# Will this change to a Trainium2 kernel pass its check?

The kernel runs 3 model parts in a row (dino, conformer, roberta) on the 8 cores of one Trainium2 chip. It is written with Tile and Bass and kept as a source tree under src/, which a build step joins into one file. The check builds it, runs it in the instruction-level simulator with the race detector on, and compares the outputs with a reference. The source before the change passes.

## The change

~~~diff
--- a/src/roberta/ffn.py
+++ b/src/roberta/ffn.py
@@ -16,14 +16,15 @@
         k, w = self.k, self.k.w[self.layer, "w_up"]
         w_of = lambda kk, j: w(kk, P * chunks[j], P)
         return Columns(self.nc, dst, per, w_of, lambda kk: k.y_T[:, kk, half(X)], KD)
-    def up_first(self, X):
+    def up_first(self, X, part):
         k = self.k
-        self._begin()
-        for b in range(4):
-            self.ps["up", X, b] = k.bank([P, 4, P])
-        dst = [self.ps["up", X, c // 4][:, c % 4, :] for c in range(KF)]
-        self.hidden = self._hidden(X, dst, range(KF), 4)
-        k.last_pe = self.hidden.by_k(*range(4))
+        if not part:
+            self._begin()
+            for b in range(4):
+                self.ps["up", X, b] = k.bank([P, 4, P])
+            dst = [self.ps["up", X, c // 4][:, c % 4, :] for c in range(KF)]
+            self.hidden = self._hidden(X, dst, range(KF), 4)
+        k.last_pe = self.hidden.by_k(2 * part, 2 * part + 1)
     def up_second(self, X, b):
         self.k.last_pe = self.hidden.rest(range(4, KD), range(4 * b, 4 * b + 4))
     def gelu_four(self, X, b, i):
--- a/src/roberta/guard.py
+++ b/src/roberta/guard.py
@@ -55,33 +55,38 @@
         order = k.banks.free
         k.banks.free = order[::-1]
         with tc.If(self.flag[X] > 0):
-            heads = k.areas["acts"].tile([P, KF, T], BF16, "hT")
-            keys, queries = (heads[0:DH, H * i : H * (i + 1), :] for i in range(2))
-            for what, to, tokens in ((KEYS, keys, slice(0, T)), (QUERIES, queries, half(X))):
-                for par in range(2):
-                    rows = self.sources[what][DH * par : DH * (par + 1), :, tokens]
-                    nc.vector.tensor_copy(to[:, par::2, tokens], rows)
-            s, turned, out = k.bank([P, T]), k.bank([P, KO, P], BF16), k.bank([P, DH])
+            sums, turned = k.bank([P, 512]), k.bank([P, KO, P], BF16)
+            s, out = sums[:, 0:T], sums[:, T : T + DH]
             tile = lambda name, *shape: k.areas["small"].tile([P, *shape], BF16, f"x_{name}", bufs=1)[:]
-            prob, probT, mix = tile("prob", T), tile("probT", 2, P), tile("mix", H, DH)
-            with tc.For_i(0, H) as h:
-                of_head = lambda x: x[:, bass.ds(h, 1), :].rearrange("p o t -> p (o t)")
-                nc.tensor.matmul(s[:], of_head(queries)[:, half(X)], of_head(keys), start=True, stop=True)
-                soft = RowSoftmax(nc, k.areas["small"], s[:], scale=SCALE)
-                soft.find_max()
-                soft.exp(prob)
-                turn_tiles(nc, lambda kc: turned[:, kc, :], lambda kc: prob[:, half(kc)], k.consts.ident[:], range(2))
-                nc.vector.tensor_copy(probT, turned[:, 0:2, :])
-                v_of = lambda kc: v[:, kc, bass.ds(h, 1), 0:DH].rearrange("p o e -> p (o e)")
-                accumulate(nc, out[:], lambda kc: probT[:, kc, :], v_of, range(2))
-                soft.invert()
-                nc.vector.tensor_scalar_mul(of_head(mix), out[:], soft.inverse[:])
+            prob, probT, mix, queries = tile("prob", T), tile("probT", 2, P), tile("mix", H, DH), tile("queries", H, P)
+            self._by_head(queries[0:DH], QUERIES, slice(0, 4), half(X))
+            for g in range(2):
+                keys = k.areas["probs"].tile([P, 2, 2, 2, P], BF16, "pT")
+                keys = keys[0:DH].rearrange("p a b c t -> p (a b) (c t)")
+                self._by_head(keys, KEYS, slice(2 * g, 2 * g + 2), slice(0, T))
+                with tc.For_i(0, 4) as i:
+                    of_head = lambda x, h: x[:, bass.ds(h, 1), :].rearrange("p o t -> p (o t)")
+                    h = i + 4 * g
+                    nc.tensor.matmul(s, of_head(queries[0:DH], h), of_head(keys, i), start=True, stop=True)
+                    soft = RowSoftmax(nc, k.areas["small"], s, scale=SCALE)
+                    soft.find_max()
+                    soft.exp(prob)
+                    turn_tiles(nc, lambda kc: turned[:, kc, :], lambda kc: prob[:, half(kc)], k.consts.ident[:], range(2))
+                    nc.vector.tensor_copy(probT, turned[:, 0:2, :])
+                    v_of = lambda kc: of_head(v[:, kc, :, 0:DH], h)
+                    accumulate(nc, out, lambda kc: probT[:, kc, :], v_of, range(2))
+                    soft.invert()
+                    nc.vector.tensor_scalar_mul(of_head(mix, h), out, soft.inverse[:])
             rows = mix.rearrange("p h e -> p (h e)")
             chunk = lambda c: rows[:, P * c : P * (c + 1)]
             turn_tiles(nc, lambda c: turned[:, c, :], chunk, k.consts.ident[:], range(KO))
             for c in range(KO):
                 add_bias(nc, mixT[:, c, :], turned[:, c, :], bias_of(c), False)
-            for t in (s, turned, out):
+            for t in (sums, turned):
                 k.release(t)
         k.banks.free = order
+    def _by_head(self, to, what, chunks, tokens):
+        for par in range(2):
+            rows = self.sources[what][DH * par : DH * (par + 1), chunks, tokens]
+            self.nc.vector.tensor_copy(to[:, par::2, :], rows)
 
--- a/src/roberta/plan.py
+++ b/src/roberta/plan.py
@@ -8,7 +8,7 @@
     Area("x_in", 4),
     Area("keep", 49),
     Area("raw", 8),
-    Area("small", 11, whole=True, bufs=2),
+    Area("small", 13, whole=True, bufs=2),
     Area("acts", 12),
     Area("probs", 4, bufs=2),
     Area("z", 4, bufs=2),
--- a/src/roberta/stages.py
+++ b/src/roberta/stages.py
@@ -11,7 +11,7 @@
     PVA0 DA0 STB0 PB0 z1 flA PVA1 DA1 xTA0 xcA0@a STB1 PB1 z1 flB xTA1 xcA1 z1 exA OA10 OA11 uA1@a OA0 OA1 uA0@a
     RB1 RB0 PVB0 DB0 PVB1 DB1 z1 xTB0 xcB0@a z1 xTB1 xcB1@a z1 exB aA1
     norm_columns OB10 OB11 gelu uB1@a OB0 OB1 uB0@a aA0 w16@v gA nA0 z3@A1 z3@A0 tA0 nA1 tA1 eA4@a tA2 eA0 eA6
-    eA1 eA7 eA2 eA3 upA eA5@a yA0 yA1 yA2 geA4 geA5 geA6 geA0 geA1 geA7 yA3 geA12 geA8 geA9 geA2 geA3 geA13
+    eA1 eA7 eA2 eA3 upA0 upA1 eA5@a yA0 yA1 yA2 geA4 geA5 geA6 geA0 geA1 geA7 yA3 geA12 geA8 geA9 geA2 geA3 geA13
     geA10 geA14 geA15 geA11
 """
 ATTENTION = """
@@ -19,9 +19,9 @@
     KA3 ftB2 frB@p feB5@a KeA1@a feB0 feB1 VB0 feB2 feB3 feB6 feB7 KB2 KB3 VeA KB0 KB1 QeA1 KeB1 KeA0@a KeB0@a
     VB1 skA sqA nkA nqA VB2 skB nkB fiA STA0 gaA deA PA0 STA1 PA1 VB3 VeB RA0 RA1
     PVA0 DA0 QB0 flA PVA1 DA1 QB1 QeB0@a xTA0 xcA0@a QB2 xTA1 xcA1 QB3 QeB1@a exA OA0 sqB OA1 uA0@a nqB OA10 fiB gaB OA11 deB
-    uA1 STB0 PB0 STB1 PB1 RB1 RB0 PVB0 DB0 z1 flB PVB1 DB1 aA0 {after_A} xTB0 xcB0@a z1 xTB1 xcB1@a z1 exB aA1 gA@p
-    OB10 OB11 gelu uB1@a OB0 OB1 nA0 nA1 tA0 tA1 tA2 eA0 uB0 eA1 eA6 eA2 eA7 eA4@a eA5@a eA3 upA
-    yA0 geA0 geA1 geA2 geA3 yA1 geA4 yA2 geA8 geA9 geA5 geA10 yA3 geA11 geA6 geA7 geA12 geA13 geA14 geA15
+    uA1 STB0 PB0 STB1 PB1 RB1 RB0 PVB0 z1 flB PVB1 z1 aA0 {after_A} aA1 gA@p DB0 nA0 nA1 tA0 eA0 eA1 xTB0 xcB0@a tA1
+    eA4@a eA5@a tA2 eA6 eA7 eA2 eA3 upA0 DB1 xTB1 xcB1@a gelu upA1 exB OB10 OB11 uB1@a OB0 OB1 uB0 yA0 geA0 geA1 geA2 geA3
+    yA1 geA4 yA2 geA8 geA9 geA5 geA10 yA3 geA11 geA6 geA7 geA12 geA13 geA14 geA15
 """
 def ffn(k, steps, layer, store):
     if layer == 0:
--- a/src/roberta/steps.py
+++ b/src/roberta/steps.py
@@ -73,7 +73,7 @@
             "R": lambda: att.o_residual(X, n),
             "O": lambda: att.o_mm(X, n // 10, n % 10),
             "u": lambda: att.o_send(X, n, on_act),
-            "up": lambda: ffn.up_first(X),
+            "up": lambda: ffn.up_first(X, n),
             "y": lambda: ffn.up_second(X, n),
             "ge": lambda: ffn.gelu_four(X, *divmod(n, 4)),
             "dn": lambda: ffn.down_mm(X, n // 10, range(4 * (n % 10), 4 * (n % 10) + 4)),
~~~

## Review

The change moves the fallback's keys and queries from acts to probs and small, splits up_first in two parts and reorders DB0, DB1 and upA. The first question is which files make up src/ and therefore where areas, banks and steps are defined.

~~~text
$ wc -l src/*
     1 src/NAME
   206 src/build.py
   120 src/common/arena.py
    35 src/common/constants.py
   101 src/common/exchange.py
    37 src/common/home.py
    55 src/common/matmul.py
    22 src/common/names.py
    65 src/common/norm.py
    62 src/common/order.py
    32 src/common/program.py
    28 src/common/softmax.py
    89 src/common/stream.py
    82 src/common/turns.py
    82 src/common/vectors.py
   115 src/conformer/attention.py
    29 src/conformer/config.py
   106 src/conformer/conv.py
    63 src/conformer/guard.py
   105 src/conformer/mlp.py
    86 src/conformer/mlp_1.py
    51 src/conformer/mlp_2.py
    42 src/conformer/norm.py
   115 src/conformer/plan.py
    60 src/conformer/project.py
    66 src/conformer/traffic.py
   150 src/dino/attention.py
    45 src/dino/config.py
    53 src/dino/down.py
    79 src/dino/gate_up.py
   106 src/dino/guard.py
    49 src/dino/ln1.py
   117 src/dino/ln2.py
   122 src/dino/plan.py
    49 src/dino/projections.py
    66 src/dino/sidejobs.py
   178 src/dino/start.py
    54 src/dino/traffic.py
    81 src/dino/units.py
    10 src/main.py
   115 src/roberta/attention.py
    36 src/roberta/config.py
    70 src/roberta/ffn.py
    86 src/roberta/guard.py
    56 src/roberta/norm.py
    84 src/roberta/plan.py
    74 src/roberta/stages.py
    30 src/roberta/start.py
    94 src/roberta/steps.py
    34 src/roberta/traffic.py
    73 src/schedule.py
  3766 total
~~~

The listing shows src/roberta/ with guard.py, ffn.py, plan.py, stages.py and steps.py. This read of src/roberta/guard.py asks who triggers the fallback, what its sources are and which tiles the old fallback held.

~~~text
$ cat -n src/roberta/guard.py | sed -n '1,80p'
1	import concourse.bass as bass
2	from src.common.matmul import accumulate, add_bias, turn_tiles
3	from src.common.names import ALU, AXIS, BF16, F32, I32, P
4	from src.common.softmax import RowSoftmax
5	from src.roberta.config import DH, H, KF, KO, T, half
6	SAFE_SCORE = 60.0
7	SCALE = 0.125
8	SAFE_NORM = SAFE_SCORE / SCALE
9	KEYS, QUERIES = range(2)
10	def place(k):
11	    nc, keep = k.nc, k.areas["keep"]
12	    k.head_rows = keep.tile([P, 2], BF16, "head_rows")
13	    nc.vector.memset(k.head_rows[:], 0.0)
14	    for par in range(2):
15	        nc.vector.memset(k.head_rows[DH * par : DH * (par + 1), par : par + 1], 1.0)
16	class Guard:
17	    def __init__(self, k, qT, kT):
18	        self.k, self.nc, self.sources = k, k.nc, (kT, qT)
19	        small = lambda name, X, dtype=F32, rows=P: k.areas["small"].tile([rows, 1], dtype, f"{name}{X}")
20	        self.top, self.scale = ([small(name, X) for X in range(2)] for name in ("top", "scale"))
21	        self.too_large = [small("too_large", X, BF16) for X in range(2)]
22	        self.unsafe = [small("unsafe", X, I32, 1) for X in range(2)]
23	        self.squares, self.bank, self.flag = {}, None, {}
24	    def square(self, what, X):
25	        proof = int((what, X) == (QUERIES, 1))
26	        if proof not in self.squares:
27	            tile = self.k.areas["acts"].tile([P, KF, T], BF16, "hT")
28	            self.squares[proof] = tile[:, 0:8, :].rearrange("p (w c) t -> p w c t", w=2)
29	        x, to = self.sources[what][:, :, half(X)], self.squares[proof][:, what, :, half(X)]
30	        self.nc.vector.tensor_tensor(out=to, in0=x, in1=x, op=ALU.mult)
31	    def norms(self, what, X):
32	        if self.bank is None:
33	            self.bank, self.n = self.k.bank([P, 512]), 0
34	        squares = self.squares[int((what, X) == (QUERIES, 1))]
35	        for c in range(4):
36	            out = self.bank[:, self.n : self.n + 2]
37	            self.n += 2
38	            self.k.mm(out, squares[:, what, c, half(X)], self.k.head_rows[:], True, True)
39	    def find(self, X):
40	        self.nc.vector.reduce_max(out=self.top[X][:], in_=self.bank[:, 0 : self.n], axis=AXIS.X)
41	        others = self.top[0][:] if X else 0.0
42	        self.nc.vector.tensor_scalar(self.too_large[X][:], self.top[X][:], others, SAFE_NORM, ALU.max, ALU.is_gt)
43	    def gather(self, X):
44	        self.k.mm(self.bank[:, 64:65], self.k.consts.ones[:], self.too_large[X][:], True, True)
45	    def decide(self, X):
46	        found, tensor_scalar = self.bank[:, 64:65], self.nc.vector.tensor_scalar
47	        tensor_scalar(self.scale[X][:], found, 0.5, SCALE, ALU.is_le, ALU.mult)
48	        tensor_scalar(self.unsafe[X][:], found[0:1], 0.5, None, ALU.is_gt)
49	        self.k.release(self.bank)
50	        self.bank = None
51	    def load_flag(self, X):
52	        self.flag[X] = self.nc.values_load(self.unsafe[X][:], min_val=0, max_val=1)
53	    def exact(self, X, v, mixT, bias_of):
54	        k, nc, tc = self.k, self.nc, self.k.tc
55	        order = k.banks.free
56	        k.banks.free = order[::-1]
57	        with tc.If(self.flag[X] > 0):
58	            heads = k.areas["acts"].tile([P, KF, T], BF16, "hT")
59	            keys, queries = (heads[0:DH, H * i : H * (i + 1), :] for i in range(2))
60	            for what, to, tokens in ((KEYS, keys, slice(0, T)), (QUERIES, queries, half(X))):
61	                for par in range(2):
62	                    rows = self.sources[what][DH * par : DH * (par + 1), :, tokens]
63	                    nc.vector.tensor_copy(to[:, par::2, tokens], rows)
64	            s, turned, out = k.bank([P, T]), k.bank([P, KO, P], BF16), k.bank([P, DH])
65	            tile = lambda name, *shape: k.areas["small"].tile([P, *shape], BF16, f"x_{name}", bufs=1)[:]
66	            prob, probT, mix = tile("prob", T), tile("probT", 2, P), tile("mix", H, DH)
67	            with tc.For_i(0, H) as h:
68	                of_head = lambda x: x[:, bass.ds(h, 1), :].rearrange("p o t -> p (o t)")
69	                nc.tensor.matmul(s[:], of_head(queries)[:, half(X)], of_head(keys), start=True, stop=True)
70	                soft = RowSoftmax(nc, k.areas["small"], s[:], scale=SCALE)
71	                soft.find_max()
72	                soft.exp(prob)
73	                turn_tiles(nc, lambda kc: turned[:, kc, :], lambda kc: prob[:, half(kc)], k.consts.ident[:], range(2))
74	                nc.vector.tensor_copy(probT, turned[:, 0:2, :])
75	                v_of = lambda kc: v[:, kc, bass.ds(h, 1), 0:DH].rearrange("p o e -> p (o e)")
76	                accumulate(nc, out[:], lambda kc: probT[:, kc, :], v_of, range(2))
77	                soft.invert()
78	                nc.vector.tensor_scalar_mul(of_head(mix), out[:], soft.inverse[:])
79	            rows = mix.rearrange("p h e -> p (h e)")
80	            chunk = lambda c: rows[:, P * c : P * (c + 1)]
~~~

The listing shows src/roberta/plan.py with 84 lines, where the change widens the area small from 11 to 13. This read asks how the areas are sized.

~~~text
$ cat -n src/roberta/plan.py | sed -n '1,80p'
1	from src.common.arena import Area
2	from src.common.names import BF16, F32, P
3	from src.common.program import Layer
4	from src.common.stream import weight
5	from src.common.vectors import ColumnBlocks, PoolVectors
6	from src.roberta.config import D, H, KD, NL, T, VP
7	AREAS = (
8	    Area("x_in", 4),
9	    Area("keep", 49),
10	    Area("raw", 8),
11	    Area("small", 11, whole=True, bufs=2),
12	    Area("acts", 12),
13	    Area("probs", 4, bufs=2),
14	    Area("z", 4, bufs=2),
15	    Area("zn", 4, bufs=2),
16	    Area("residuals", 6, bufs=3),
17	)
18	WEIGHTS = {
19	    "w_k": (2, 16, True), "w_q": (2, 16, True), "w_v": (2, 4, True),
20	    "w_o": (1, 4, False), "w_up": (1, 32, False), "w_down": (1, 4, False),
21	}
22	VECTOR_BLOCKS = ((("b_q", "b_k", "b_v", "b_up"), P), (("g_a", "b_a"), P), (("g_m", "b_m"), 2 * P))
23	PLACES = ((64, 0), (96, 32))
24	class Roberta(Layer):
25	    def __init__(self, prog, ins, out):
26	        super().__init__(prog, "roberta", AREAS, ins, out)
27	        self.x_in = self.areas["x_in"].tile([P, 2, D], BF16, "x_in")
28	        self.u, self.res, self.fin, self.x_ps, self.rows, self.counted = {}, {}, {}, {}, {}, {}
29	        self.last_pe = self.last_sum = None
30	        self.plan_loads()
31	    def plan_loads(self):
32	        self.w = {}
33	        for layer in range(NL):
34	            for name, (per, reads, packed) in WEIGHTS.items():
35	                if name == "w_down" and layer == NL - 1:
36	                    reads += 1
37	                self.w[layer, name] = weight(f"{name}{layer}", self.ins[name][layer, :, :], per, packed, reads)
38	        self.vec = ColumnBlocks(self.nc, self.ins, *VECTOR_BLOCKS)
39	        vectors = [load.on(self.nc.scalar) for load in self.vec.loads(self.areas["small"])]
40	        self.stream.plan(*vectors, *self.w.values())
41	    def place(self):
42	        keep = self.areas["keep"]
43	        self.x_T, self.y_T = (keep.tile([P, KD, T], BF16, n) for n in ("x_T", "y_T"))
44	        self.v_tiles = [keep.tile([P, 2, H, VP], BF16, f"v{i}") for i in range(2)]
45	        self.recv = [keep.tile([P, D], BF16, f"recv{i}") for i in range(4)]
46	        for X in range(2):
47	            self.u[0, X] = self.u[1, X] = keep.tile([P, D], BF16, f"u{X}")
48	    def bias(self, name, layer, c, n=1):
49	        return self.vec(name, layer * self.vec.block_of(name).count(name) // NL + c, n)
50	    def affine(self, site, layer, kk):
51	        return tuple(self.vec(name, layer * KD + kk) for name in (("g_a", "b_a"), ("g_m", "b_m"))[site])
52	    def load_rows(self):
53	        ins, raw = self.ins, PoolVectors(self.nc, self.areas["raw"], 4, D)
54	        self.raw = raw
55	        raw.load(0, 3, ins["b_o"][0:1, :])
56	        for names, places in zip((("g_a", "b_a"), ("g_m", "b_m")), PLACES):
57	            for name, p in zip(names, places):
58	                raw.load(p, 0, ins[name][:, :])
59	        self.bo_row = self.areas["z"].tile([P, D], BF16, "bo_row", tag="z")
60	        raw.spread(self.bo_row[:], 0, 3)
61	        raw.load(PLACES[0][1], 0, ins["b_down"][:, :], add=True)
62	        raw.load(PLACES[1][1], 0, ins["b_o"][1:NL, :], add=True)
63	    def spread_rows(self):
64	        for layer in range(NL):
65	            for site in range(2):
66	                tiles = [self.areas["keep"].tile([P, D], BF16, f"row_{what}{site}{layer}") for what in "gs"]
67	                for t, p in zip(tiles, PLACES[site]):
68	                    self.raw.spread(t[:], p, layer)
69	                self.rows[site, layer] = tiles
70	        self.areas["raw"].end()
71	    def bank(self, shape, dtype=F32, n=1):
72	        return self.banks.bank(shape, dtype, n)
73	    def release(self, t):
74	        self.banks.release(t)
75	    def mm(self, out, lhsT, rhs, start, stop, **kwargs):
76	        self.last_pe = self.nc.tensor.matmul(out, lhsT=lhsT, rhs=rhs, start=start, stop=stop, **kwargs)
77	        return self.last_pe
78	    def transpose(self, out, in_):
79	        self.last_pe = self.nc.tensor.transpose(out, in_, self.consts.ident[:])
80	        return self.last_pe
~~~

The listing shows src/roberta/stages.py with 74 lines, where the change reorders the steps. This read asks what the whole step order is in the old source and how the layers are joined.

~~~text
$ cat -n src/roberta/stages.py | sed -n '1,74p'
1	from src.common.arena import BankQueue
2	from src.common.home import HOME_SENT
3	from src.common.names import ALU
4	from src.roberta.config import NL
5	from src.roberta.steps import Steps
6	from src.roberta.traffic import open_block
7	FIRST = """
8	    TA0 cA0@a kA0 TA1 cA1@a qA0 kA1 TA2 cA2@a qA1 kA2 TA3 cA3@a columns qA2 kA3 qA3 KeA0@a KeA1@a QeA0 QeA1
9	    VA0 VA1 TB0 cB0 TB1 cB1@a TB2 cB2 TB3 cB3@a skA VA2 VA3 VeA@a rsA kB0 kB1 kB2 kB3 nkA KeB0@a KeB1@a rsB qB0 qB1
10	    qB2 qB3 QeB1 QeB0 skB VB0 nkB VB1 sqA nqA VB2 fiA STA0 gaA deA PA0 STA1 PA1 VB3 VeB sqB RA0 RA1 nqB fiB gaB deB
11	    PVA0 DA0 STB0 PB0 z1 flA PVA1 DA1 xTA0 xcA0@a STB1 PB1 z1 flB xTA1 xcA1 z1 exA OA10 OA11 uA1@a OA0 OA1 uA0@a
12	    RB1 RB0 PVB0 DB0 PVB1 DB1 z1 xTB0 xcB0@a z1 xTB1 xcB1@a z1 exB aA1
13	    norm_columns OB10 OB11 gelu uB1@a OB0 OB1 uB0@a aA0 w16@v gA nA0 z3@A1 z3@A0 tA0 nA1 tA1 eA4@a tA2 eA0 eA6
14	    eA1 eA7 eA2 eA3 upA eA5@a yA0 yA1 yA2 geA4 geA5 geA6 geA0 geA1 geA7 yA3 geA12 geA8 geA9 geA2 geA3 geA13
15	    geA10 geA14 geA15 geA11
16	"""
17	ATTENTION = """
18	    fuB1 VA0 QA2 QA0 KA2 VA1 KA0 VA2 QA1 KA1 QA3 QeA0@a faB0 faB1 {after_B} fgB@p fnB0 ftB0 fnB1 VA3 ftB1 feB4@a
19	    KA3 ftB2 frB@p feB5@a KeA1@a feB0 feB1 VB0 feB2 feB3 feB6 feB7 KB2 KB3 VeA KB0 KB1 QeA1 KeB1 KeA0@a KeB0@a
20	    VB1 skA sqA nkA nqA VB2 skB nkB fiA STA0 gaA deA PA0 STA1 PA1 VB3 VeB RA0 RA1
21	    PVA0 DA0 QB0 flA PVA1 DA1 QB1 QeB0@a xTA0 xcA0@a QB2 xTA1 xcA1 QB3 QeB1@a exA OA0 sqB OA1 uA0@a nqB OA10 fiB gaB OA11 deB
22	    uA1 STB0 PB0 STB1 PB1 RB1 RB0 PVB0 DB0 z1 flB PVB1 DB1 aA0 {after_A} xTB0 xcB0@a z1 xTB1 xcB1@a z1 exB aA1 gA@p
23	    OB10 OB11 gelu uB1@a OB0 OB1 nA0 nA1 tA0 tA1 tA2 eA0 uB0 eA1 eA6 eA2 eA7 eA4@a eA5@a eA3 upA
24	    yA0 geA0 geA1 geA2 geA3 yA1 geA4 yA2 geA8 geA9 geA5 geA10 yA3 geA11 geA6 geA7 geA12 geA13 geA14 geA15
25	"""
26	def ffn(k, steps, layer, store):
27	    if layer == 0:
28	        k.areas["x_in"].end()
29	        scratch = k.consts.scratch[:, 0:1]
30	        k.nc.gpsimd.tensor_tensor(out=scratch, in0=scratch, in1=scratch, op=ALU.add)
31	    steps("w10 rA aB0 aB1 gB nB0 nB1" if layer == 0 else "w14 rA aB0 aB1 gB@p nB0 nB1")
32	    steps("DNA0 DNA1 tB0 eB0 eB1 eB2 eB3 tB1 tB2 eB4 eB5 eB6 eB7 DNA2")
33	    steps.ffn.up(1, range(0, 2))
34	    steps("DNA3 fuA0 fuA1 rB")
35	    steps.ffn.up(1, range(2, 4))
36	    steps("w6")
37	    if layer == 0:
38	        store(4)
39	    steps.ffn.up_pipeline(1, range(4, 9))
40	    steps("faA0 faA1 fgA@p fnA0 fnA1 frA@p")
41	    steps.ffn.up(1, range(9, 10))
42	    steps.ffn.up_pipeline(1, range(10, 15))
43	    steps.ffn.up(1, range(15, 16))
44	    steps("exp dnB0 dnB1 dnB2 dnB3 fuB0 ftA0 feA0 feA1 feA2 feA3 ftA1 ftA2 feA4@a feA5@a feA6@a feA7@a")
45	    steps("dnB10 dnB11 dnB12 dnB13")
46	def last_ffn(k, steps, store):
47	    steps("rA aB0 aB1 gB@p nB0 nB1")
48	    steps("dnA0 dnA1 dnA2 dnA3 fuA0 tB0 eB0 eB1 eB2 eB3 tB1 tB2 eB4 eB5 eB6 eB7")
49	    steps("dnA10 dnA11 dnA12 dnA13 fuA1 rB faA0 faA1 fgA@p")
50	    store(8, k.last_pe)
51	    steps.norm(1, 0).finish_half()
52	    steps.ffn.up(1, range(0, 1))
53	    steps.ffn.up_pipeline(1, range(1, 15))
54	    steps.ffn.up(1, range(15, 16))
55	    steps("exp_ln dnB0 dnB1 dnB2 dnB3 fuB0 dnB20 dnB21 dnB22 dnB23 fuB2 faB0 dnB30 dnB31 dnB32 dnB33 fuB3 faB2 faB3")
56	    steps("fgB@x")
57	    steps.norm(1, 1).finish_half()
58	def layers(k, store):
59	    k.banks = BankQueue(k.arena.psum)
60	    open_block(k)
61	    k.spread_rows()
62	    steps = None
63	    for layer in range(NL):
64	        steps = Steps(k, layer, steps)
65	        if layer == 0:
66	            steps(FIRST)
67	        else:
68	            k.banks.order()
69	            steps(ATTENTION.format(after_A="w16@v" if layer == 1 else "w12@v", after_B="w16@v"))
70	        if layer < NL - 1:
71	            ffn(k, steps, layer, store)
72	        else:
73	            last_ffn(k, steps, store)
74	    k.exchange.sent(HOME_SENT, [t[:] for t in k.fin.values()], block=True)
~~~

The listing shows src/roberta/steps.py with 94 lines, where the change passes n to up_first. This read asks what each step code such as D, xT, fl, up and gelu calls, and how n is parsed.

~~~text
$ cat -n src/roberta/steps.py | sed -n '1,80p'
1	import re
2	from src.common.names import ACTF
3	from src.common.norm import EXP, NEWTON, POW
4	from src.common.stream import BRISK
5	from src.roberta.attention import Attention
6	from src.roberta.ffn import Ffn
7	from src.roberta.guard import KEYS, QUERIES
8	from src.roberta.norm import Norm
9	from src.roberta.start import make_columns, read_input, start_residual, turn_input
10	class Steps:
11	    def __init__(self, k, layer, prev):
12	        self.k, self.layer, self.prev = k, layer, prev
13	        self.att, self.ffn = Attention(k, layer), Ffn(k, layer)
14	        self.norms = {}
15	    def norm(self, site, X):
16	        if (site, X) not in self.norms:
17	            self.norms[site, X] = Norm(self.k, site, self.layer, X)
18	        return self.norms[site, X]
19	    def ffn_side(self):
20	        return self if self.ffn.started or self.prev is None else self.prev
21	    def __call__(self, text):
22	        for token in text.split():
23	            self.run(token)
24	    def run(self, token):
25	        k, att, ffn = self.k, self.att, self.ffn
26	        if token in ("exp", "gelu"):
27	            return k.prog.preload(ACTF.Exp if token == "exp" else ACTF.Gelu_apprx_tanh)
28	        if token == "exp_ln":
29	            return k.prog.preload_exp_ln()
30	        if token in ("columns", "norm_columns"):
31	            return make_columns(k, *((0,) if token == "columns" else (1, 2)))
32	        if weights := re.fullmatch(r"w(\d+)(@v)?", token):
33	            behind = k.last_sum if weights.group(2) else k.last_pe
34	            return k.stream.run_kib(256 * int(weights.group(1)), behind=behind, depth=BRISK)
35	        if throwaway := re.fullmatch(r"z(\d+)(?:@(f?)([AB])(\d))?", token):
36	            n, site, half_name, ch = throwaway.groups()
37	            return k.warm(int(n), k.counted[site == "f", "AB".index(half_name), int(ch)] if half_name else None)
38	        token, _, engine = token.partition("@")
39	        on_act = engine == "a"
40	        kind, half_name, index = re.fullmatch(r"([A-Za-z]+?)([AB])(\d*)", token).groups()
41	        X, n = "AB".index(half_name), int(index or 0)
42	        if kind in ("a", "g", "n", "t", "e", "r", "fa", "fg", "fn", "ft", "fe", "fr"):
43	            site = int(kind[0] == "f")
44	            owner = self.ffn_side() if site else self
45	            return self.norm_step(owner.norm(site, X), site, kind[-1], n, on_act, engine)
46	        return {
47	            "T": lambda: turn_input(k, X, n),
48	            "c": lambda: read_input(k, X, n, on_act),
49	            "k": lambda: att.qk_by_k("w_k", X, n),
50	            "q": lambda: att.qk_by_k("w_q", X, n),
51	            "rs": lambda: start_residual(k, X),
52	            "V": lambda: att.v_mm(X, (2 * n, 2 * n + 1)),
53	            "Ve": lambda: att.v_evac(X, on_act),
54	            "K": lambda: att.qk_mm("w_k", X, n),
55	            "Q": lambda: att.qk_mm("w_q", X, n),
56	            "Ke": lambda: att.qk_evac("w_k", X, n, on_act),
57	            "Qe": lambda: att.qk_evac("w_q", X, n, on_act),
58	            "sk": lambda: att.guard.square(KEYS, X),
59	            "sq": lambda: att.guard.square(QUERIES, X),
60	            "nk": lambda: att.guard.norms(KEYS, X),
61	            "nq": lambda: att.guard.norms(QUERIES, X),
62	            "fi": lambda: att.guard.find(X),
63	            "ga": lambda: att.guard.gather(X),
64	            "de": lambda: att.guard.decide(X),
65	            "fl": lambda: att.guard.load_flag(X),
66	            "ex": lambda: att.exact(X),
67	            "ST": lambda: att.probs_mm(X, n),
68	            "P": lambda: att.probs_exp(X, n),
69	            "PV": lambda: att.values(X, n),
70	            "D": lambda: att.divide(X, n),
71	            "xT": lambda: att.mix_T(X, n),
72	            "xc": lambda: att.mix_T_evac(X, n, on_act),
73	            "R": lambda: att.o_residual(X, n),
74	            "O": lambda: att.o_mm(X, n // 10, n % 10),
75	            "u": lambda: att.o_send(X, n, on_act),
76	            "up": lambda: ffn.up_first(X),
77	            "y": lambda: ffn.up_second(X, n),
78	            "ge": lambda: ffn.gelu_four(X, *divmod(n, 4)),
79	            "dn": lambda: ffn.down_mm(X, n // 10, range(4 * (n % 10), 4 * (n % 10) + 4)),
80	            "DN": lambda: ffn.down_both(X, range(4 * n, 4 * n + 4)),
~~~

In ATTENTION the diff of src/roberta/stages.py puts exB after upA0, DB1 and upA1, and steps.py shows up, D, xT, xc and ex go to Ffn and Attention. The question of this read is which PSUM and SBUF tiles Attention holds across PVB, DB, xTB, exB and OB.

~~~text
$ cat -n src/roberta/attention.py | sed -n '1,80p'
1	from src.common.matmul import Columns, add_bias, add_rows, copy
2	from src.common.names import ACTF, ALU, BF16, P, spread_inner
3	from src.common.softmax import divide
4	from src.roberta.config import DH, DL, H, KD, KO, T, VP, col, half
5	from src.roberta.guard import Guard
6	from src.roberta.start import swapped
7	from src.roberta.traffic import send
8	class Attention:
9	    def __init__(self, k, layer):
10	        self.k, self.nc, self.layer = k, k.nc, layer
11	        self.qT, self.kT = (k.areas["acts"].tile([P, 4, T], BF16, n) for n in ("qT", "kT"))
12	        self.v = k.v_tiles[layer % 2]
13	        self.guard = Guard(k, self.qT, self.kT)
14	        self.ps, self.sums, self.pT, self.mix, self.mixT = {}, {}, {}, {}, {}
15	    def v_mm(self, X, kks=range(KD)):
16	        k, w = self.k, self.k.w[self.layer, "w_v"]
17	        if kks[0] == 0:
18	            self.ps["v", X] = k.bank([P, DL])
19	        for kk in kks:
20	            k.mm(self.ps["v", X][:], k.x_T[:, kk, half(X)], w(kk, 0, DL), kk == 0, kk == KD - 1)
21	    def v_evac(self, X, on_act):
22	        ps = self.ps["v", X]
23	        copy(self.nc, self.v[:, X, :, 0:DH], ps[:].rearrange("p (h e) -> p h e", h=H), on_act)
24	        self.k.release(ps)
25	    def _qk_sums(self, name, X, *groups):
26	        k, w = self.k, self.k.w[self.layer, name]
27	        for g in groups:
28	            self.ps[name, X, g] = k.bank([P, 2, P])
29	        dst = [self.ps[name, X, g][:, i, :] for g in groups for i in range(2)]
30	        w_of = lambda kk, j: w(kk, P * (2 * groups[0] + j), P)
31	        return Columns(self.nc, dst, 2, w_of, lambda kk: k.x_T[:, kk, half(X)], KD)
32	    def qk_mm(self, name, X, c):
33	        g, i = divmod(c, 2)
34	        if i == 0:
35	            self.sums[name, X, g] = self._qk_sums(name, X, g)
36	        self.k.last_pe = self.sums[name, X, g].whole(i)
37	    def qk_by_k(self, name, X, q):
38	        if q == 0:
39	            self.sums[name, X] = self._qk_sums(name, X, 0, 1)
40	        self.k.last_pe = self.sums[name, X].by_k(2 * q, 2 * q + 1)
41	    def qk_evac(self, name, X, g, on_act):
42	        k, ps, bias = self.k, self.ps[name, X, g], {"w_q": "b_q", "w_k": "b_k"}[name]
43	        dst = self.qT if name == "w_q" else self.kT
44	        cs = slice(2 * g, 2 * g + 2)
45	        if name == "w_q" and self.layer == 0:
46	            at = dst[:].rearrange("p c (x t) -> p c x t", t=P)[:, cs, swapped(k, X), :].rearrange("p c o t -> p c (o t)")
47	            both = spread_inner(k.bias(bias, self.layer, 2 * g, 2), P)
48	            self.nc.vector.tensor_tensor(out=at, in0=ps[:], in1=both, op=ALU.add)
49	        elif on_act:
50	            for i in range(2):
51	                c = 2 * g + i
52	                add_bias(self.nc, dst[:, c, half(X)], ps[:, i, :], k.bias(bias, self.layer, c), True)
53	        else:
54	            both = spread_inner(k.bias(bias, self.layer, 2 * g, 2), P)
55	            self.nc.vector.tensor_tensor(out=dst[:, cs, half(X)], in0=ps[:], in1=both, op=ALU.add)
56	        k.release(ps)
57	    def probs_mm(self, X, g):
58	        k = self.k
59	        st = self.ps["st", X, g] = k.bank([P, 2, 2, 2, P], n=2)
60	        for pair in range(2):
61	            c = 2 * g + pair
62	            for kc in range(2):
63	                for par in range(2):
64	                    rows = slice(64 * par, 64 * (par + 1))
65	                    keys, queries = self.kT[rows, c, half(kc)], self.qT[rows, c, half(X)]
66	                    k.mm(st[:, par, pair, kc, :], keys, queries, True, True)
67	    def probs_exp(self, X, g):
68	        k, st = self.k, self.ps["st", X, g]
69	        p = self.pT[X, g] = k.areas["probs"].tile([P, 2, 2, 2, P], BF16, "pT")
70	        flat = lambda t: t[:].rearrange("p a b c q -> p (a b c q)")
71	        self.nc.scalar.activation(out=flat(p), in_=flat(st), func=ACTF.Exp, scale=self.guard.scale[X][:])
72	        k.release(st)
73	    def values(self, X, g):
74	        k = self.k
75	        ps = self.ps["pv", X, g] = k.bank([P, 4, VP])
76	        for i in range(4):
77	            pair, par = divmod(i, 2)
78	            for kc in range(2):
79	                v = self.v[:, kc, 4 * g + i, 0 : DH + 1]
80	                k.mm(ps[:, i, 0 : DH + 1], self.pT[X, g][:, par, pair, kc, :], v, kc == 0, kc == 1)
~~~

The guard uses accumulate, turn_tiles and add_bias, and the FFN uses Columns. The question of this read is what start and stop flags by_k and rest set, and how turn_tiles and accumulate write PSUM in src/common/matmul.py.

~~~text
$ cat -n src/common/matmul.py | sed -n '1,55p'
1	from src.common.names import ACTF, ALU, P
2	def accumulate(nc, out, lhs_of, rhs_of, ks, first=True, last=True, **how):
3	    for i, k in enumerate(ks):
4	        mm = nc.tensor.matmul(out, lhs_of(k), rhs_of(k), start=first and i == 0, stop=last and i == len(ks) - 1, **how)
5	    return mm
6	def add_rows(nc, out, ident, rows, first=False, last=False):
7	    return nc.tensor.matmul(out, ident, rows, start=first, stop=last)
8	def warm(nc, zeros, acc, n):
9	    last = None
10	    for _ in range(n):
11	        last = nc.tensor.matmul(acc, zeros[:, 0:P], zeros[:, 0 : acc.shape[1]], start=True, stop=True)
12	    return last
13	def bank_slices(tiles, n, per):
14	    out = []
15	    for t in tiles:
16	        for bank in range(t.shape[1] // 512):
17	            out += [t[:, bank * 512 + i * n : bank * 512 + (i + 1) * n] for i in range(per)]
18	    return out
19	class Columns:
20	    def __init__(self, nc, dst, per, w_of, h_of, kt):
21	        self.nc, self.dst, self.per, self.w_of, self.h_of, self.kt = nc, dst, per, w_of, h_of, kt
22	    def by_k(self, *ks):
23	        for k in ks:
24	            for j, out in enumerate(self.dst):
25	                ends = dict(start=k == 0 and j % self.per == 0, stop=k == self.kt - 1)
26	                mm = self.nc.tensor.matmul(out, self.w_of(k, j), self.h_of(k), skip_group_check=True, **ends)
27	        return mm
28	    def rest(self, ks, js):
29	        for j in js:
30	            w_of = lambda k: self.w_of(k, j)
31	            mm = accumulate(self.nc, self.dst[j], w_of, self.h_of, ks, first=False, skip_group_check=True)
32	        return mm
33	    def whole(self, *js):
34	        for j in js or range(len(self.dst)):
35	            mm = accumulate(self.nc, self.dst[j], lambda k: self.w_of(k, j), self.h_of, range(self.kt))
36	        return mm
37	def turn_tiles(nc, dst_of, src_of, ident, ks):
38	    for k in ks:
39	        last = nc.tensor.transpose(dst_of(k), src_of(k), ident)
40	    return last
41	def copy(nc, out, in_, on_act):
42	    return nc.scalar.copy(out, in_) if on_act else nc.vector.tensor_copy(out, in_)
43	def add_bias(nc, out, in_, bias, on_act):
44	    if on_act:
45	        return nc.scalar.activation(out, in_, ACTF.Identity, bias=bias)
46	    return nc.vector.tensor_scalar(out, in_, bias, None, ALU.add)
47	def activate(nc, func, pairs, bias_of):
48	    for j, (out, in_) in pairs:
49	        last = nc.scalar.activation(out, in_, func, bias=bias_of(j))
50	    return last
51	def scale_and_shift(nc, out, in_, gain, shift, on_act, func=ACTF.Identity):
52	    if on_act:
53	        return nc.scalar.activation(out, in_, func, bias=shift, scale=gain)
54	    assert func == ACTF.Identity
55	    return nc.vector.tensor_scalar(out, in_, gain, shift, ALU.mult, ALU.add)
~~~

The fallback now takes two pT tiles from probs, whose ring has two slots per plan.py, and FIRST places exA after PB0 and PB1 but before PVB0 and PVB1, which read pT[B]. attention.py lines 69 and 80 name that tile. The question here is what exact, divide, mix_T and the o steps hold and whether exact allocates unconditionally.

~~~text
$ cat -n src/roberta/attention.py | sed -n '76,115p'
76	        for i in range(4):
77	            pair, par = divmod(i, 2)
78	            for kc in range(2):
79	                v = self.v[:, kc, 4 * g + i, 0 : DH + 1]
80	                k.mm(ps[:, i, 0 : DH + 1], self.pT[X, g][:, par, pair, kc, :], v, kc == 0, kc == 1)
81	    def divide(self, X, g):
82	        k, ps = self.k, self.ps["pv", X, g]
83	        mix = self.mix[X, g] = k.areas["small"].tile([P, 256], BF16, "mix")
84	        rec = k.areas["small"].tile([P, 4], ps.dtype, "rec")
85	        self.nc.vector.reciprocal(rec[:], ps[:, :, DH])
86	        divide(self.nc, mix[:].rearrange("p (h e) -> p h e", h=4), ps[:, :, 0:DH], rec[:])
87	        k.release(ps)
88	    def mix_T(self, X, g):
89	        k = self.k
90	        if X not in self.mixT:
91	            self.mixT[X] = k.areas["small"].tile([P, KO, P], BF16, "mixT")
92	        ps = self.ps["xT", X, g] = k.bank([P, 2, P], BF16)
93	        for j in range(2):
94	            k.transpose(ps[:, j, :], self.mix[X, g][:, P * j : P * (j + 1)])
95	    def mix_T_evac(self, X, g, on_act):
96	        k, ps = self.k, self.ps["xT", X, g]
97	        for j in range(2):
98	            c = 2 * g + j
99	            add_bias(self.nc, self.mixT[X][:, c, :], ps[:, j, :], k.bias("b_v", self.layer, c), on_act)
100	        k.release(ps)
101	    def exact(self, X):
102	        self.guard.exact(X, self.v, self.mixT[X], lambda c: self.k.bias("b_v", self.layer, c))
103	    def o_residual(self, X, ch):
104	        k = self.k
105	        ps = self.ps["o", X, ch] = k.bank([P, 512])
106	        k.last_pe = add_rows(self.nc, ps[:], k.consts.half_ident[:], k.res[0, X][:, col(ch)], first=True)
107	    def o_mm(self, X, ch, g):
108	        k, ps, w = self.k, self.ps["o", X, ch], self.k.w[self.layer, "w_o"]
109	        for kk in (2 * g, 2 * g + 1):
110	            k.mm(ps[:], self.mixT[X][:, kk, :], w(kk, col(ch).start, 512), False, kk == KO - 1)
111	    def o_send(self, X, ch, on_act=True):
112	        k, ps = self.k, self.ps["o", X, ch]
113	        copy(self.nc, k.u[0, X][:, col(ch)], ps[:], on_act)
114	        k.release(ps)
115	        send(k, 0, X, ch, k.u[0, X])
~~~

The pool mechanics decide the pT hazard. The question is what docs say of rotating buffers, tile release and use of a tile after its slot was taken again.

~~~text
$ grep -rnE 'bufs|[Rr]otat|slot|[Dd]eadlock' docs
(library or docs, not printed)
~~~

attention.py line 102 shows exact runs without a condition in Python, so the pT allocations are always traced. docs/SKILL.md line 169 points to programming-models/02-tile.md for the reasons why Tile lets an instruction wait. The question is which lines of that page speak of release, slots and reuse.

~~~text
$ grep -rnE 'release|slot|Deadlock|stale|bufs|offset' docs/trainium-docs/programming-models/02-tile.md
(library or docs, not printed)
~~~

The hits of the grep in 02-tile.md include line 206, on slot waits. The question is whether the scheduler can hoist PVB0 above the If.

~~~text
$ cat -n docs/trainium-docs/programming-models/02-tile.md | sed -n '198,277p'
(library or docs, not printed)
~~~

src/schedule.py has 73 lines in the listing and may hold both the layer order and the tile context. The question is how the context is built and whether the written order is kept.

~~~text
$ cat -n src/schedule.py | sed -n '1,73p'
1	import contextlib
2	from src.common.names import BF16, P
3	from src.common.program import Program
4	from src.common.stream import BRISK, EASY, STEADY
5	from src.conformer.attention import attention
6	from src.conformer.conv import convolution
7	from src.conformer.mlp_1 import Start, mlp_1
8	from src.conformer.mlp_2 import mlp_2
9	from src.conformer.plan import Conformer
10	from src.conformer.traffic import load_x, open_early, open_late
11	from src.dino.attention import attend
12	from src.dino.down import mlp_down
13	from src.dino.gate_up import rest_of_hidden
14	from src.dino.ln2 import oproj_ln2_gate_up
15	from src.dino.plan import Dino
16	from src.dino.start import ln1_and_qk
17	from src.dino.traffic import open_attention, open_mlp
18	from src.roberta.plan import Roberta
19	from src.roberta.stages import layers
20	from src.roberta.start import prepare
21	def run(tc, ins, outs):
22	    with contextlib.ExitStack() as stack:
23	        schedule = Schedule(Program(tc, stack), ins, outs)
24	        with tc.manual_schedule():
25	            schedule.run_dino()
26	            schedule.run_conformer()
27	            schedule.run_roberta()
28	class Schedule:
29	    def __init__(self, prog, ins, outs):
30	        self.prog, self.ins, self.outs = prog, ins, outs
31	        self.stream, self.backlog = prog.stream, prog.backlog
32	    def run_dino(self):
33	        k = self.dino = Dino(self.prog, self.ins[0], self.outs[0])
34	        k.place_attention()
35	        open_attention(k)
36	        ln1_and_qk(k)
37	        attend(k)
38	        k.place_mlp()
39	        open_mlp(k)
40	        oproj_ln2_gate_up(k)
41	        rest_of_hidden(k)
42	        self.conformer = Conformer(self.prog, self.ins[1], self.outs[1], self.dino.home)
43	        self.conformer.place()
44	        self.conformer.make_constants()
45	        self.stream.upto(self.conformer.f1up, depth=EASY)
46	        self.start = Start(self.conformer)
47	        mlp_down(k, self.beside_down, self.start.turn)
48	    def beside_down(self, i):
49	        if i == 8:
50	            load_x(self.conformer)
51	            self.stream.upto(self.conformer.f1down, depth=BRISK)
52	        if i == 10:
53	            bank = self.dino.areas["down_ps"].tile([P, 1024], BF16, "vectors", tag="down")
54	            self.start.normalize(bank)
55	    def run_conformer(self):
56	        c = self.conformer
57	        self.backlog.add(self.dino.home)
58	        open_early(c)
59	        mlp_1(c, self.start, lambda: self.backlog.run(3))
60	        attention(c, lambda: self.backlog.run(2))
61	        self.roberta = Roberta(self.prog, self.ins[2], self.outs[2])
62	        open_late(c, self.roberta.x_in)
63	        convolution(c)
64	        mlp_2(c, self.roberta.x_in, self.beside_mlp_2)
65	        self.backlog.add(c.home)
66	    def beside_mlp_2(self, what):
67	        if what == "up":
68	            self.stream.upto(self.roberta.w[0, "w_o"], depth=BRISK)
69	            prepare(self.roberta)
70	        elif what == "rows":
71	            self.stream.upto(self.roberta.w[0, "w_up"], depth=STEADY)
72	    def run_roberta(self):
73	        layers(self.roberta, self.backlog.run)
~~~

schedule.py line 24 wraps the three parts in manual_schedule, and 02-tile.md lines 204 to 206 say the If keeps its place and that a slot freed only later on the same engine stops the build. Does the build stop on the pT slots that exA asks for in FIRST?

## Verdict

1. The change moves the fallback's keys from hT in acts to two pT tiles of probs, adds x_queries in small, merges s and out into one bank, splits up_first and reorders ATTENTION.
2. Before, guard.exact took nothing from probs; attention.py line 69 did. plan.py line 13 gives that ring two slots.
3. In FIRST (stages.py lines 11 and 12, unchanged there) PB0 and PB1 come before exA, and PVB0 and PVB1 after it. At exA both slots hold pT[B], which attention.py line 80 reads on PE.
4. exact is traced whatever the flag is. Its vector copy into keys needs a slot whose release needs PVB0. schedule.py line 24 runs the three parts in manual_schedule; 02-tile.md lines 204 to 206 keep the If and its body in place. The matmuls of the If on PE need keys and precede PVB0 on PE: a cycle.
5. In ATTENTION, exA precedes PB0 and exB follows PVB1, so the ring is free there.
6. by_k starts only at k 0, so the split of up_first keeps its sums.

Forecast: deadlock.

## The check

~~~text
tile_stack_dino_conformer_roberta_b.py: 49 modules, 3616 lines
E   concourse.bass_interp.DeadlockException: Deadlock detected!
E   Tile pT_19241 (needed by I-19232, BassTileConditionalBlock from src/roberta/guard.py:57) is waiting for a slot of tag 'roberta probs.pT.729' of pool 'sbuf' (bufs=2); all of that tag's slots are held by pT_19161, pT_19207.
E   If the tiles on a line above must be live at the same time, raise bufs= for their tag or give some of them another tag.
E   If tiles on the same bytes must be live at the same time, give one of them other bytes, for example with offset= or a larger ring window.
Core 0 deadlocked waiting for tile slot pT_19241 (space=SB, bytes=262144, tag=Some("roberta probs.pT.729_sbuf_95")) in I-19232
(cores stuck: [0]; every core's waits and its program are in check.log)
1 failed
~~~

## Finding the cause

The run stopped at the build on a pT slot of roberta probs.pT, wanted by the If of src/roberta/guard.py line 57 and held by two pT tiles, which answers the question with yes. The question now is whether issuing PVB0 and PVB1 before exA in FIRST removes the cycle.

The message names a pT tile needed by the conditional block at src/roberta/guard.py line 57, with both slots of the tag held by two other pT tiles. In FIRST of src/roberta/stages.py, PB0 and PB1 allocate pT[B,0] and pT[B,1] from the two-slot ring of probs (plan.py line 13, attention.py line 69). PVB0 and PVB1, which read them (attention.py line 80), are written after exA. The changed guard.exact takes its keys from that same tag, so the If waits for a slot that these later matmuls free. Under manual_schedule (schedule.py line 24), PVB0 on PE cannot pass the If, whose body also holds matmuls on PE. The line of the change that set it off is the keys allocation from probs with tag pT; the old code took hT from acts.

~~~diff
--- a/src/roberta/stages.py
+++ b/src/roberta/stages.py
@@ -8,8 +8,8 @@
     TA0 cA0@a kA0 TA1 cA1@a qA0 kA1 TA2 cA2@a qA1 kA2 TA3 cA3@a columns qA2 kA3 qA3 KeA0@a KeA1@a QeA0 QeA1
     VA0 VA1 TB0 cB0 TB1 cB1@a TB2 cB2 TB3 cB3@a skA VA2 VA3 VeA@a rsA kB0 kB1 kB2 kB3 nkA KeB0@a KeB1@a rsB qB0 qB1
     qB2 qB3 QeB1 QeB0 skB VB0 nkB VB1 sqA nqA VB2 fiA STA0 gaA deA PA0 STA1 PA1 VB3 VeB sqB RA0 RA1 nqB fiB gaB deB
-    PVA0 DA0 STB0 PB0 z1 flA PVA1 DA1 xTA0 xcA0@a STB1 PB1 z1 flB xTA1 xcA1 z1 exA OA10 OA11 uA1@a OA0 OA1 uA0@a
-    RB1 RB0 PVB0 DB0 PVB1 DB1 z1 xTB0 xcB0@a z1 xTB1 xcB1@a z1 exB aA1
+    PVA0 DA0 STB0 PB0 z1 flA PVA1 DA1 xTA0 xcA0@a STB1 PB1 z1 flB xTA1 xcA1 PVB0 PVB1 z1 exA OA10 OA11 uA1@a OA0 OA1 uA0@a
+    RB1 RB0 DB0 DB1 z1 xTB0 xcB0@a z1 xTB1 xcB1@a z1 exB aA1
     norm_columns OB10 OB11 gelu uB1@a OB0 OB1 uB0@a aA0 w16@v gA nA0 z3@A1 z3@A0 tA0 nA1 tA1 eA4@a tA2 eA0 eA6
     eA1 eA7 eA2 eA3 upA0 upA1 eA5@a yA0 yA1 yA2 geA4 geA5 geA6 geA0 geA1 geA7 yA3 geA12 geA8 geA9 geA2 geA3 geA13
     geA10 geA14 geA15 geA11
~~~

The kernel likely builds and passes: the last readers of pT[B,0] and pT[B,1] stand ahead of exA, so both slots can be freed before the If. Banks at exA are RA0, RA1, the two of PVB0 and PVB1, sums and turned, six of eight.

~~~text
tile_stack_dino_conformer_roberta_b.py: 49 modules, 3616 lines
Relative error of output 0 in the simulator: 2.994e-03
Relative error of output 1 in the simulator: 4.664e-03
Relative error of output 2 in the simulator: 7.109e-03
1 passed
~~~

## Why

In src/roberta/guard.py the changed exact takes its keys from probs under the tag pT, a ring of two slots in src/roberta/plan.py. In FIRST of src/roberta/stages.py, PB0 and PB1 allocate pT tiles before exA, while PVB0 and PVB1, their readers on PE, were written after it; exact's If has PE matmuls too. The build deadlocked: the conditional block at guard.py line 57 waited for a pT slot, and two other pT tiles held both. The message does not name those as PB0's and PB1's, but moving PVB0 and PVB1 ahead of exA made the kernel pass; moving one alone was not run.

In FIRST, the build failed with exA's pT request after PB0 and PB1 but before PVB0 and PVB1; it held with no pT tile in exact, as before the change, and with PVB0 and PVB1 ahead of exA.

Read before the verdict: src/roberta/guard.py:1-80, src/roberta/plan.py:1-80, src/roberta/stages.py:1-74, src/roberta/steps.py:1-80, src/roberta/attention.py:1-80, src/common/matmul.py:1-55, src/roberta/attention.py:76-115, docs/trainium-docs/programming-models/02-tile.md:198-277, src/schedule.py:1-73.
